# Will this change to a Trainium2 kernel pass its check?

The kernel runs 3 model parts in a row (siglip, confl, internlm) on the 8 cores of one Trainium2 chip. It is written with Tile and Bass and kept as a source tree under src/, which a build step joins into one file. The check builds it, runs it in the instruction-level simulator with the race detector on, and compares the outputs with a reference. The source before the change passes.

## The change

~~~diff
--- a/src/common/sems.py
+++ b/src/common/sems.py
@@ -15,6 +15,7 @@
             setattr(self, n, [tc.alloc_semaphore(f"{n}{h}") for h in range(2)])
         for n in REMOTE:
             setattr(self, n, tc.alloc_semaphore(n, fresh=True))
+        self.val_in = [tc.alloc_semaphore(f"val_in{i}") for i in range(4)]
         self.sends = 0
         self.pieces = {}
         self.gat, self.sct = (self.gat0, self.gat1), ((self.sct00, self.sct01), (self.sct10, self.sct11))
--- a/src/common/warm.py
+++ b/src/common/warm.py
@@ -2,9 +2,6 @@
     zeros = a["sel"][:, 0, 16:17].broadcast_to([128, 512])
     for _ in range(n):
         nc.tensor.matmul(a.f32(bank), a["ident"][:, :], zeros, start=True, stop=True, skip_group_check=True)
-def shift(nc, a, n, bank):
-    for _ in range(n):
-        nc.tensor.matmul(a.f32(bank, 1), a["ident"][:, :], a["sel"][:, 0, 16:17], start=True, stop=True, skip_group_check=True)
 def table(nc, a, func, i):
     nc.scalar.activation(a["junk"][0:1, i : i + 1], a["ident32"][0:1, 0:1], func)
 
--- a/src/internlm/mix.py
+++ b/src/internlm/mix.py
@@ -29,8 +29,8 @@
         for b in range(half * n, half * n + n, 2):
             part, c = divmod(b, plan.VB)
             if b % plan.KB == 0:
-                for which in (0, 100):
-                    t.wait_ge(*stream.at(plan.VAL[b // plan.KB] + which))
+                for ready in plan.loaded(s, stream, b // plan.KB):
+                    t.wait_ge(*ready)
             for i in range(2):
                 last = b % n == n - 2 and i == 1
                 x = t.matmul(out[:, b % n : b % n + 2, :], a[f"v{part}"][:, c // 2, i, :], weights[:, b // 2, i, :, :], start=False, stop=last, skip_group_check=True)
--- a/src/internlm/plan.py
+++ b/src/internlm/plan.py
@@ -1,5 +1,6 @@
 KEY = range(40, 48)
 VAL = range(50, 58)
+POOL = 4
 W = range(60, 66)
 WO = 66
 KB, KQ, VB = 16, 8, 32
@@ -14,11 +15,19 @@
         stream.load(eng, KEY[c], a["kTc"][:, KB * c : KB * c + KB, :].rearrange("p b e -> p (b e)"), src[c, :, :])
 def values(eng, a, stream, ins, chunks):
     for c in chunks:
-        src = ins["internlm_v_past"][KB * c : KB * c + KB].rearrange("(n z) k (p x) e -> z p (n k) (x e)", z=2, x=2)
-        part, lo = divmod(KB * c, VB)
-        for z in range(2):
-            out = a[f"v{part}"][64 * z : 64 * z + 64, lo // 2 : lo // 2 + KB // 2, :, :].rearrange("p n x e -> p n (x e)")
-            stream.load(eng, VAL[c] + 100 * (1 - z), out, src[z])
+        for z, (out, src) in enumerate(pairs(a, ins, c)):
+            stream.load(eng, VAL[c] + 100 * (1 - z), out, src)
+def pairs(a, ins, c):
+    src = ins["internlm_v_past"][KB * c : KB * c + KB].rearrange("(n z) k (p x) e -> z p (n k) (x e)", z=2, x=2)
+    part, lo = divmod(KB * c, VB)
+    for z in range(2):
+        yield a[f"v{part}"][64 * z : 64 * z + 64, lo // 2 : lo // 2 + KB // 2, :, :].rearrange("p n x e -> p n (x e)"), src[z]
+def values_pool(nc, a, s, ins):
+    for c in range(POOL, 8):
+        for out, src in pairs(a, ins, c):
+            nc.gpsimd.dma_start(out=out, in_=src).then_inc(s.val_in[c - POOL], 16)
+def loaded(s, stream, c):
+    return [(s.val_in[c - POOL], 32)] if c >= POOL else [stream.at(VAL[c] + i) for i in (0, 100)]
 def weights(eng, a, stream, ins):
     for i, n in enumerate("qkv"):
         for t in range(2):
--- a/src/prologue.py
+++ b/src/prologue.py
@@ -67,10 +67,6 @@
     iplan.last(nc.sync, a, stream, ins)
     wait(s.gat[0], 6)
     values(3, 4)
-    wait(s.sct[1][1], 6)
-    keys(7, 8)
-    wait(s.gat[1], 7)
-    values(4, 8)
 def columns(nc, a, s, vs, vt, vc):
     ps = a.f32(7, vs.w)
     nc.tensor.wait_ge(s.col_act, 1)
--- a/src/schedule.py
+++ b/src/schedule.py
@@ -10,6 +10,7 @@
 from src.confl import plan as cplan
 from src.confl import qkv as cqkv
 from src.internlm import keys, mix, scores, spread
+from src.internlm import plan as iplan
 from src.internlm import qkv as iqkv
 from src.siglip import attn as sattn
 from src.siglip import chain as schain
@@ -17,7 +18,7 @@
 from src.siglip import start
 ACT = mybir.ActivationFunctionType
 BF = mybir.dt.bfloat16
-def blocks(nc, a, s, stream, vs, vc, full):
+def blocks(nc, a, s, stream, ins, vs, vc, full):
     S, C = (lambda n: a["vecS"][:, vs.col[n] :]), (lambda n: a["vecC"][:, vc.col[n] :])
     C1 = lambda n: C(n)[:, 0:1]
     key = lambda c: keys.chunk(nc, a, s, stream, c, (4, 7))
@@ -127,6 +128,10 @@
     down2(0, 1, {})
     own.seed(nc, a, s, 1, 5, 256)
     up2(1, 0, {2: lambda: got(1, 5, 0.5, True)})
+    nc.scalar.wait_ge(s.sct[1][1], ARRIVE * 6)
+    iplan.keys(nc.scalar, a, stream, ins, (7,))
+    outputs.arrived(nc.scalar, s.yout0, 2)
+    nc.scalar.nop().then_inc(s.fin, 1)
     def last_norm():
         own.average(nc, a, s, 1, 5)
         chain.final(nc, a, s, 1, 5)
@@ -145,8 +150,9 @@
         send()
     mix.scatter(nc, a, s)
     warm(nc, a, 9, 0)
-def tail(nc, a, s, full):
+def tail(nc, a, s, ins, full):
     outputs.send(nc, s, s.yout1, (full[2], a["y1_1"][:, :], 0))
+    iplan.values_pool(nc, a, s, ins)
     table(nc, a, ACT.Exp, 5)
     iqkv.project(nc, a, s, 7)
     iqkv.rotate(nc, a, s)
@@ -170,8 +176,8 @@
         start.run(nc, a, s, stream, a["vecS"][:, vs.col["b_q"] :], lambda: prologue.first_columns(nc, a, s, vs), lambda: prologue.columns(nc, a, s, vs, vt, vc),
                   lambda: prologue.small(nc, a, s, stream, ins))
         prologue.bulk(nc, a, s, stream, ins, pid)
-        blocks(nc, a, s, stream, vs, vc, full)
-        tail(nc, a, s, full)
+        blocks(nc, a, s, stream, ins, vs, vc, full)
+        tail(nc, a, s, ins, full)
         own.rows(nc, a, s, 0, own.place(a, 0, 5, 256))
         mix.values(nc, a, s, stream)
         mix.gather(nc, a, s)
@@ -182,8 +188,6 @@
         outputs.arrived(nc.scalar, s.yout2, 1)
         nc.scalar.nop().then_inc(s.fin3, 1)
         mix.project(nc, a, s, stream, 7)
-        outputs.arrived(nc.sync, s.yout0, 2)
-        nc.sync.nop().then_inc(s.fin, 1)
         exchange.sent(nc, s)
         nc.gpsimd.wait_ge(s.sent0, outputs.ENGINES.bit_count() * 5)
         nc.gpsimd.wait_ge(s.hello, 16)
--- a/src/siglip/attn.py
+++ b/src/siglip/attn.py
@@ -1,5 +1,4 @@
 from src.common import attention, gains, mlp
-from src.common.warm import shift
 from src.siglip import chain, ff, plan, qkv
 from src.siglip.config import D, DH
 def run(nc, a, s, stream):
@@ -7,7 +6,6 @@
     k = lambda hd: a["kT"][:, hd, :]
     v = lambda c, hd: a["V"][:, c, hd * DH : hd * DH + DH]
     mix = lambda hd, h: a["mixT"][0:DH, hd, h * 256 : h * 256 + 256]
-    shift(nc, a, 45, 2)
     for sem in (s.qk_dve, s.qk_act):
         nc.tensor.wait_ge(sem, 2)
     def fill():
~~~

## Review

The change moves the value loads for chunks 4 to 7 onto gpsimd with new semaphores val_in and removes waits on gat and sct from the prologue. Which files does src hold?

~~~text
$ wc -l src/*
    1 src/NAME
  206 src/build.py
   27 src/common/arena.py
   89 src/common/attention.py
   34 src/common/consts.py
   15 src/common/exchange.py
   30 src/common/gains.py
   57 src/common/mlp.py
   24 src/common/outputs.py
   76 src/common/own.py
   61 src/common/plan.py
   29 src/common/rsqrt.py
   20 src/common/sems.py
   13 src/common/split.py
   13 src/common/stream.py
    4 src/common/tokens.py
   32 src/common/vectors.py
    9 src/common/warm.py
   24 src/confl/attn.py
   32 src/confl/chain.py
    5 src/confl/config.py
   72 src/confl/conv.py
   23 src/confl/ff.py
   45 src/confl/plan.py
   73 src/confl/qkv.py
   34 src/confl/tables.py
    3 src/internlm/config.py
   20 src/internlm/keys.py
   59 src/internlm/mix.py
   28 src/internlm/plan.py
   53 src/internlm/qkv.py
   75 src/internlm/scores.py
   27 src/internlm/spread.py
    6 src/main.py
   84 src/prologue.py
  194 src/schedule.py
   37 src/siglip/attn.py
   14 src/siglip/chain.py
    4 src/siglip/config.py
   21 src/siglip/entry.py
   21 src/siglip/ff.py
   28 src/siglip/plan.py
   84 src/siglip/qkv.py
   28 src/siglip/start.py
 1834 total
~~~

The listing shows 44 source files, among them src/schedule.py with 194 lines and src/prologue.py with 84 lines. In which order does src/schedule.py place work in lines 18 to 97?

~~~text
$ cat -n src/schedule.py | sed -n '18,97p'
18	ACT = mybir.ActivationFunctionType
19	BF = mybir.dt.bfloat16
20	def blocks(nc, a, s, stream, vs, vc, full):
21	    S, C = (lambda n: a["vecS"][:, vs.col[n] :]), (lambda n: a["vecC"][:, vc.col[n] :])
22	    C1 = lambda n: C(n)[:, 0:1]
23	    key = lambda c: keys.chunk(nc, a, s, stream, c, (4, 7))
24	    got = lambda h, k, factor, seeded=False: chain.collect(nc, a, s, h, k, factor, seeded)
25	    take = lambda h: chain.handover(nc, a, s, h, 1, 288)
26	    go = lambda h, k: chain.settle(nc, a, s, h, k)
27	    out = lambda h, k: own.launch(nc, a, s, h, k, 256)
28	    keep = lambda h, k: own.save(nc, a, s, h, k, 256)
29	    sattn.run(nc, a, s, stream)
30	    table(nc, a, ACT.Gelu_apprx_tanh, 0)
31	    schain.settle(nc, a, s, 0)
32	    gains.add(nc, s, gains.M, (S("b_up")[:, 0:4], a.f32(7, 4)), (S("b_up")[0:26, 4:5], a.f32(7, 5)[0:26, 4:5]))
33	    own.launch(nc, a, s, 0, 0, 288)
34	    own.save(nc, a, s, 0, 0, 288)
35	    schain.collect(nc, a, s, 1)
36	    fold1 = ff.fold(nc, a, s, stream, "f1", gains.F1, 4, cplan.F1UP, C("b_f1up")[:, 0:4])
37	    warm(nc, a, 3, 2)
38	    schain.settle(nc, a, s, 1)
39	    own.launch(nc, a, s, 1, 0, 288)
40	    exchange.window(nc, s)
41	    own.save(nc, a, s, 1, 0, 288)
42	    fold1()
43	    warm(nc, a, 7, 2)
44	    up_bias = S("b_up")[:, 0:5]
45	    sff.up(nc, a, s, stream, 0, up_bias, {})
46	    tables.loaded(nc, s, stream)
47	    tables.expand(nc, a, s, stream, a["taps"])
48	    cqkv.clear(nc, a, s)
49	    sff.down(nc, a, s, stream, 0, {})
50	    sff.up(nc, a, s, stream, 1, up_bias, {3: lambda: take(0), 4: lambda: go(0, 1)})
51	    sff.down(nc, a, s, stream, 1, {1: lambda: out(0, 1)})
52	    table(nc, a, ACT.Silu, 1)
53	    tables.turn(nc, a, s)
54	    warm(nc, a, 3, 4)
55	    up1 = lambda h, hooks: ff.up(nc, a, s, stream, h, "f1", 10 + 4 * h, 3, C("b_f1up"), cplan.F1UP, hooks)
56	    down1 = lambda h, hooks: ff.down(nc, a, s, stream, h, "f1", 10 + 4 * h, (24 + 4 * h, 20 + 4 * h, 4), cplan.F1DOWN, hooks)
57	    up1(0, {2: lambda: take(1), 3: lambda: go(1, 1)})
58	    down1(0, {0: lambda: out(1, 1)})
59	    nc.tensor.wait_ge(s.tab_dve, 3)
60	    key(0)
61	    cqkv.fold(nc, a, s, stream, C("b_q")[:, 0:3])
62	    nc.tensor.wait_ge(s.up_act, 14)
63	    warm(nc, a, 7, 0)
64	    up1(1, {2: lambda: got(0, 2, 0.5), 3: lambda: go(0, 2)})
65	    down1(1, {})
66	    nc.gpsimd.wait_ge(s.sct[1][1], ARRIVE * 3)
67	    out(0, 2)
68	    own.seed(nc, a, s, 1, 2, 256)
69	    key(1)
70	    got(1, 2, 0.5, True)
71	    go(1, 2)
72	    nc.tensor.wait_ge(s.kt_act, 4)
73	    warm(nc, a, 10, 0)
74	    cqkv.project(nc, a, s, stream, 0, 4, C1)
75	    out(1, 2)
76	    cqkv.rotate(nc, a, s, 0)
77	    warm(nc, a, 4, 5)
78	    cqkv.project(nc, a, s, stream, 1, 4, C1)
79	    table(nc, a, ACT.Exp, 2)
80	    cqkv.rotate(nc, a, s, 1)
81	    keep(1, 2)
82	    nc.gpsimd.wait_ge(s.gat[1], ARRIVE * 4)
83	    outputs.send(nc, s, s.yout0, *((full[0], a[f"y0_{h}"][:, :], h) for h in range(2)))
84	    attn.run(nc, a, s, stream, 8, 4, (32, 28, 4), 3, lambda: conv.fold(nc, a, s, C("b_u")[:, 0:2]))
85	    table(nc, a, ACT.Sigmoid, 3)
86	    go(0, 3)
87	    out(0, 3)
88	    key(2)
89	    keep(0, 3)
90	    got(1, 3, 1.0, True)
91	    go(1, 3)
92	    out(1, 3)
93	    keep(1, 3)
94	    for b in range(4):
95	        mlp.free(nc, s, b)
96	    warm(nc, a, 5, 2)
97	    conv.glu(nc, a, s, stream, 0, 5, C1)
~~~

The listing of src gave src/schedule.py 194 lines, of which the second half holds the places where the change adds its waits and loads. What stands before and after the added scalar wait and the added gpsimd loads, from line 98 on?

~~~text
$ cat -n src/schedule.py | sed -n '98,177p'
98	    warm(nc, a, 4, 2)
99	    conv.glu(nc, a, s, stream, 1, 5, C1)
100	    table(nc, a, ACT.Silu, 4)
101	    nc.tensor.wait_ge(s.kt_act, 6)
102	    conv.taps(nc, a, s)
103	    iqkv.angles(nc, a)
104	    for c in (3, 4):
105	        keys.chunk(nc, a, s, stream, c, (2, 3))
106	    for h in range(2):
107	        own.seed(nc, a, s, h, 4, 256)
108	    nc.tensor.wait_ge(s.kt_act, 10)
109	    conv.norm(nc, a, s, C1)
110	    for j, h in enumerate((1, 0)):
111	        conv.project(nc, a, s, stream, h, (40 + 4 * j, 32 + 2 * j, 8 + 2 * j), {})
112	    ff.fold(nc, a, s, stream, "f2", gains.F2, 2, cplan.F2UP, C("b_f2up")[:, 0:4])()
113	    nc.tensor.wait_ge(s.cv_dve, 4)
114	    for h in (1, 0):
115	        got(h, 4, 1.0, True)
116	        go(h, 4)
117	        out(h, 4)
118	        for c in (5, 6) if h else ():
119	            key(c)
120	        keep(h, 4)
121	    warm(nc, a, 7, 2)
122	    up2 = lambda j, h, hooks: ff.up(nc, a, s, stream, h, "f2", 18 + 4 * j, 6, C("b_f2up"), cplan.F2UP, hooks)
123	    down2 = lambda j, h, hooks, later=None: ff.down(nc, a, s, stream, h, "f2", 18 + 4 * j, (48 + 4 * j, 36 + 4 * j, 12), cplan.F2DOWN, hooks, later)
124	    for t in range(2):
125	        iqkv.fold(nc, a, s, stream, C(f"ilm_g{t}"), t)
126	    up2(0, 1, {})
127	    down2(0, 1, {})
128	    own.seed(nc, a, s, 1, 5, 256)
129	    up2(1, 0, {2: lambda: got(1, 5, 0.5, True)})
130	    def last_norm():
131	        own.average(nc, a, s, 1, 5)
132	        chain.final(nc, a, s, 1, 5)
133	        spread.turn(nc, a, s)
134	    def last_factor():
135	        spread.average(nc, a, s)
136	        spread.factor(nc, a, s)
137	    rest = []
138	    last_norm()
139	    down2(1, 0, {2: last_factor}, rest)
140	    spread.launch(nc, a, s)
141	    key(7)
142	    mix.residual(nc, a, s)
143	    nc.gpsimd.wait_ge(s.gat[1], ARRIVE * 7)
144	    for send in rest:
145	        send()
146	    mix.scatter(nc, a, s)
147	    warm(nc, a, 9, 0)
148	def tail(nc, a, s, full):
149	    outputs.send(nc, s, s.yout1, (full[2], a["y1_1"][:, :], 0))
150	    table(nc, a, ACT.Exp, 5)
151	    iqkv.project(nc, a, s, 7)
152	    iqkv.rotate(nc, a, s)
153	    scores.cached(nc, a, s, lambda: (own.seed(nc, a, s, 0, 5, 256), own.total(nc, a, s, 0, 5, 256)))
154	    scores.softmax(nc, a, s, lambda: own.add(nc, a, s, 0, 5, 256, 0.5))
155	    outputs.arrived(nc.scalar, s.yout1, 1)
156	    nc.scalar.nop().then_inc(s.fin1, 1)
157	def run(tc, ins, outs):
158	    nc = tc.nc
159	    ins = {n: t[(slice(None),) * len(t.shape)] for n, t in ins.items()}
160	    a = Arena(nc, plan.SLAB)
161	    for table in plan.tables():
162	        a.place(table)
163	    s, stream = Sems(tc), Stream(tc)
164	    vs, vc, vt = vectors.Vectors(), vectors.Vectors(), vectors.Vectors()
165	    rows = (outs[0], outs[1][0:256, :], outs[1][256:512, :])
166	    full = [nc.dram_tensor(f"full{i}", list(o.shape), BF) for i, o in enumerate(rows)]
167	    done = {(s.fin, 1): [full[0][:, :]], (s.fin1, 1): [full[2][:, :]], (s.fin3, 1): [full[1][:, :]], (s.fin2, 1): a.listed(None, range(8))}
168	    with tc.tile_critical(name="layers", done=done):
169	        pid = prologue.first(nc, a, s, stream, ins, vs, vc, vt)
170	        start.run(nc, a, s, stream, a["vecS"][:, vs.col["b_q"] :], lambda: prologue.first_columns(nc, a, s, vs), lambda: prologue.columns(nc, a, s, vs, vt, vc),
171	                  lambda: prologue.small(nc, a, s, stream, ins))
172	        prologue.bulk(nc, a, s, stream, ins, pid)
173	        blocks(nc, a, s, stream, vs, vc, full)
174	        tail(nc, a, s, full)
175	        own.rows(nc, a, s, 0, own.place(a, 0, 5, 256))
176	        mix.values(nc, a, s, stream)
177	        mix.gather(nc, a, s)
~~~

Lines 129 to 149 of src/schedule.py show that the added scalar wait falls before last_norm and that the added gpsimd loads follow the send of yout1 in tail. How does src/prologue.py issue the sync loads and waits that the change cuts?

~~~text
$ cat -n src/prologue.py | sed -n '1,80p'
1	from src.common import consts, exchange, gains, vectors
2	from src.common.exchange import ARRIVE
3	from src.confl import plan as cplan
4	from src.internlm import plan as iplan
5	from src.siglip import entry, qkv
6	from src.siglip import plan as splan
7	def first(nc, a, s, stream, ins, vs, vc, vt):
8	    pid = nc.scalar.partition_id()
9	    entry.load(nc, a, s, ins, pid)
10	    splan.vectors(vs, ins)
11	    vectors.load(nc.sync, vs, a["rowS"], s.vec_in, slice(splan.FIRST))
12	    splan.load(nc, a, stream, ins)
13	    consts.make(nc, a, s)
14	    exchange.prepare(nc, s)
15	    cplan.vectors(vc, vt, ins)
16	    iplan.vectors(vc, vt, ins)
17	    cplan.vectors_pid(vc, ins, pid)
18	    vectors.load(nc.sync, vs, a["rowS"], s.vec_in1, slice(splan.FIRST, None))
19	    vectors.load(nc.sync, vt, a["rowT"], s.vec_in3)
20	    vectors.load(nc.sync, vc, a["rowC"], s.vec_in2, slice(-cplan.PIDS))
21	    vectors.load(nc.scalar, vc, a["rowC"], s.vec_in2, slice(-cplan.PIDS, None))
22	    here = nc.sync.partition_id()
23	    nc.tensor.wait_ge(s.con_dve, 1)
24	    return here
25	def first_columns(nc, a, s, vs):
26	    ps = a.f32(7, vs.w)
27	    vectors.columns(nc, a, vs, a["rowS"], ps, (s.vec_in, 16 * splan.FIRST), s.vec_pe, slice(0, 18))
28	    nc.scalar.wait_ge(s.vec_pe, 1)
29	    nc.scalar.copy(a["biasA"][:, :], ps[:, 0:9])
30	    nc.scalar.copy(a["gainA"][:, :], ps[:, 9:18]).then_inc(s.col_act, 1)
31	def small(nc, a, s, stream, ins):
32	    for eng in (nc.scalar, nc.gpsimd):
33	        eng.wait_ge(s.gat[1], ARRIVE)
34	    gains.load(nc.gpsimd, a, s, ins)
35	    splan.load_rows(nc, a, stream, ins)
36	    cplan.load_rows(nc, a, stream, ins)
37	def bulk(nc, a, s, stream, ins, pid):
38	    wait = lambda sem, n: nc.sync.wait_ge(sem, ARRIVE * n)
39	    keys = lambda *r: iplan.keys(nc.sync, a, stream, ins, range(*r))
40	    values = lambda *r: iplan.values(nc.sync, a, stream, ins, range(*r))
41	    wait(s.gat[1], 1)
42	    splan.load_rest(nc, a, s, stream, ins)
43	    cplan.load_first(nc, a, stream, ins)
44	    cplan.load(nc, a, stream, ins, cplan.WO)
45	    cplan.load(nc, a, stream, ins, cplan.PW2)
46	    nc.sync.wait_ge(s.vec_pe, 4)
47	    nc.sync.wait_ge(s.window, 1)
48	    keys(0, 3)
49	    wait(s.sct[0][1], 2)
50	    cplan.load(nc, a, stream, ins, cplan.WQ)
51	    keys(3, 4)
52	    wait(s.sct[1][1], 2)
53	    keys(4, 5)
54	    wait(s.sct[0][1], 3)
55	    keys(5, 7)
56	    wait(s.gat[1], 4)
57	    cplan.load_gated(nc, a, s, ins, pid)
58	    iplan.weights(nc.sync, a, stream, ins)
59	    values(0, 2)
60	    cplan.load_norm(nc, a, s, ins)
61	    wait(s.gat[1], 5)
62	    cplan.load_last(nc.sync, a, stream, ins, cplan.F2UP)
63	    values(2, 3)
64	    wait(s.conv, 1)
65	    cplan.load_last(nc.sync, a, stream, ins, cplan.F2DOWN)
66	    wait(s.sct[1][1], 5)
67	    iplan.last(nc.sync, a, stream, ins)
68	    wait(s.gat[0], 6)
69	    values(3, 4)
70	    wait(s.sct[1][1], 6)
71	    keys(7, 8)
72	    wait(s.gat[1], 7)
73	    values(4, 8)
74	def columns(nc, a, s, vs, vt, vc):
75	    ps = a.f32(7, vs.w)
76	    nc.tensor.wait_ge(s.col_act, 1)
77	    vectors.columns(nc, a, vs, a["rowS"], ps, (s.vec_in1, 16 * (len(vs.loads) - splan.FIRST)), s.vec_pe, slice(18, None))
78	    vectors.keep(nc, ps, a["vecS"][:, 0 : vs.w], (s.vec_pe, 2), s.vec_dve)
79	    for i, (vec, row, sem, out) in enumerate(((vt, "rowT", s.vec_in3, "taps"), (vc, "rowC", s.vec_in2, "vecC"))):
80	        ps = a.f32((2, 4)[i], vec.w)
~~~

The diff hands the value loads of chunks 4 to 7 to semaphores of their own instead of the stream. How does src/common/stream.py count its loads, and does a key load from another engine disturb that count?

~~~text
$ cat -n src/common/stream.py | sed -n '1,13p'
1	RING = 16
2	class Stream:
3	    def __init__(self, tc):
4	        self.ring, self.place = [tc.alloc_semaphore(f"load{i}") for i in range(RING)], {}
5	    def at(self, key):
6	        i = self.place[key]
7	        return self.ring[i % RING], 16 * (i // RING + 1)
8	    def load(self, eng, key, out, in_):
9	        assert key not in self.place, key
10	        i = self.place[key] = len(self.place)
11	        if i >= RING:
12	            eng.wait_ge(self.ring[i % RING], 16 * (i // RING))
13	        eng.dma_start(out=out, in_=in_).then_inc(self.ring[i % RING], 16)
~~~

The value tiles v0 to v3 and the key tile kTc are placed in src/common/plan.py or a neighbour, which is not shown yet. Where do they lie, and who else lies in those bytes?

~~~text
$ cat -n src/common/plan.py | sed -n '1,61p'
1	from concourse import mybir
2	BF, F = mybir.dt.bfloat16, mybir.dt.float32
3	SLAB = 208896
4	def chain(o, end, *items):
5	    out = {}
6	    for name, dtype, *shape in items:
7	        n = 4 if dtype == F else 2
8	        for s in shape[1:]:
9	            n *= s
10	        out[name] = (o, shape, dtype)
11	        o += -(-n // 32) * 32
12	    assert o <= end, (items[0][0], o, end)
13	    return out
14	def constants():
15	    yield chain(0, 2176, ("ident", BF, 128, 128), ("sel", BF, 128, 2, 32), ("gsum", F, 128, 128), ("selg", BF, 4, 128),
16	                ("perm", BF, 128, 128), ("fold", F, 128, 32), ("ident32", F, 128, 128), ("junk", F, 128, 8), ("ones", F, 128, 1), ("parity", F, 128, 2))
17	    yield chain(208352, 208896, ("ones1", F, 1, 128), ("eps", F, 1, 2, 2))
18	    yield chain(2176, 11072, ("biasA", BF, 128, 9), ("gainA", F, 128, 9), ("vecS", F, 128, 64),
19	                ("vecC", F, 128, 64), ("taps", F, 128, 17), ("brow", BF, 4, 8, 288), ("qkvb", F, 128, 6))
20	def owner():
21	    both = lambda name, dtype, n: ((name + "0", dtype, 128, n), (name + "1", dtype, 128, n))
22	    yield chain(11072, 22528, ("xown", F, 128, 2, 288), *both("xn", BF, 288), *both("tmp", F, 288),
23	                *both("hsend", BF, 288), ("st", F, 128, 2, 6), ("mv", F, 128, 2, 2), ("tot", F, 128, 2, 4), ("nw", F, 128, 2, 8),
24	                *both("y0_", BF, 288), *both("y1_", BF, 256), ("y2", BF, 128, 256),
25	                ("selh", BF, 128, 2, 32), ("selgh", BF, 4, 128))
26	def exchange():
27	    both = lambda name, *shape: ((name + "0", BF, *shape), (name + "1", BF, *shape))
28	    yield chain(22528, 55296, *both("hall", 128, 8, 288), *both("part", 128, 2, 1152), *both("recv", 128, 2, 1152), *both("hid", 128, 5, 256))
29	    yield chain(50176, 55296, ("y2all", BF, 128, 8, 256))
30	    yield chain(31744, 40960, ("h1", BF, 128, 9, 512))
31	    yield chain(50176, 55296, ("x64", BF, 64, 1152))
32	def scratch():
33	    yield chain(55296, 67776, ("qT", BF, 128, 2, 512), ("kT", BF, 128, 2, 512), ("V", BF, 128, 4, 144), ("P", BF, 128, 3, 512),
34	                ("PT", BF, 128, 2, 512), ("mixT", BF, 128, 2, 512), ("sm", F, 128, 4, 4))
35	    yield chain(55296, 67776, ("rowS", BF, 1, 5632))
36	    yield chain(67776, 86272, ("cs", BF, 128, 2, 4, 32), ("cexp", BF, 128, 8, 128), ("cosT", BF, 128, 512), ("sinT", BF, 128, 512),
37	                ("swap", BF, 128, 128), ("diag", BF, 128, 15, 128), ("uT", BF, 128, 526), ("qraw", BF, 128, 512), ("kraw", BF, 128, 512),
38	                ("vraw", BF, 128, 2, 256), ("rt", F, 128, 2, 256), ("sig", F, 128, 2, 256), ("cst", F, 128, 4, 6), ("cmv", F, 128, 4, 2),
39	                ("csq", F, 128, 2, 4), ("ctot", F, 128, 2, 4), ("cstall", F, 128, 8, 8), ("cn", BF, 128, 4, 128))
40	    yield chain(68288, 70336, ("inverse", BF, 128, 3, 128))
41	    yield chain(67776, 86272, ("it1", F, 128, 256), ("it2", F, 128, 128), ("rot", F, 128, 128), ("prod", F, 128, 256), ("vT", BF, 128, 128),
42	                ("vN", BF, 128, 128), ("qI", BF, 128, 128, 2), ("sT", F, 128, 256), ("im", F, 128, 6), ("isum", F, 128, 10),
43	                ("iP", F, 128, 2, 129), ("iPz", BF, 128, 2, 2, 2, 64), ("idiag", BF, 128, 2, 128), ("iPT", BF, 128, 2, 64, 2, 2), ("mixI", BF, 128, 2, 128), ("y2o", BF, 128, 256),
44	                ("rms1", F, 128, 1), ("rms", F, 128, 1), ("rscale", F, 128, 1))
45	def weights():
46	    yield chain(86272, 94464, ("normL", BF, 128, 2, 256), ("gcol", BF, 128, 41), ("bcol", BF, 128, 41), ("gain", F, 128, 41))
47	    yield chain(94880, 128480, ("sw_qkv", BF, 128, 3, 9, 144), ("sw_o", BF, 128, 2, 1152), ("sw_up", BF, 128, 9, 538), ("sw_down", BF, 128, 5, 1152))
48	    yield chain(94464, 102656, ("v0", BF, 128, 16, 2, 128))
49	    yield chain(102656, 110848, ("v1", BF, 128, 16, 2, 128))
50	    yield chain(112096, 128480, ("v2", BF, 128, 16, 2, 128), ("v3", BF, 128, 16, 2, 128))
51	    yield chain(128480, 175584, ("cw_f1up", BF, 128, 8, 512), ("cw_f1down", BF, 128, 4, 1024), ("cw_qkv", BF, 128, 3, 8, 128), ("cw_o", BF, 128, 1, 1024),
52	                ("cw_pw1", BF, 128, 2, 8, 128), ("cw_pw2", BF, 128, 1, 1024), ("cw_f2up", BF, 128, 8, 512), ("cw_f2down", BF, 128, 4, 1024))
53	    yield chain(128480, 144864, ("iw_q", BF, 128, 16, 256), ("iw_k", BF, 128, 16, 128), ("iw_v", BF, 128, 16, 128))
54	    yield chain(144864, 153056, ("iw_o", BF, 128, 16, 256))
55	    yield chain(175584, SLAB, ("kTc", BF, 128, 128, 128))
56	    yield chain(191968, 208352, ("rowT", BF, 1, 2048), ("sg_qkv", BF, 128, 3, 9, 144))
57	    yield chain(191968, 201664, ("sg_up", BF, 128, 9, 538))
58	    yield chain(175584, 191968, ("rowC", BF, 1, 4096))
59	def tables():
60	    for part in (constants, owner, exchange, scratch, weights):
61	        yield from part()
~~~

The plan lines place v2 and v3 at 112096 to 128480, inside the sw_qkv to sw_down chain at 94880 to 128480, so overwriting sw_up and sw_down is the first hazard; others are gpsimd order, sct waits on scalar, dropped sync waits, stream ring index, semaphore supply and the removed bank 2 writes. The diff replaces the wait in src/internlm/mix.py at lines 32 to 33 by plan.loaded, on the tensor engine. What reads v0 to v3 there, and what else does mix.py run on gpsimd, scalar and sync?

~~~text
$ cat -n src/internlm/mix.py | sed -n '1,59p'
1	from src.common import exchange, mlp, outputs
2	from src.common.exchange import ARRIVE
3	from src.common.warm import warm
4	from src.internlm import plan
5	from src.internlm.config import B
6	BANKS = (7, 4)
7	OUT = 0
8	def residual(nc, a, s):
9	    mlp.free(nc, s, 2)
10	    nc.tensor.wait_ge(s.y_dve, 3)
11	    nc.tensor.matmul(a.f32(2, 256), a["perm"][:, :], a["y1_1"][:, :], start=True, stop=True).then_inc(s.y2_pe, 1)
12	    nc.scalar.wait_ge(s.y2_pe, 1)
13	    nc.scalar.copy(a["y2"][:, :], a.f32(2, 256)).then_inc(s.y2_act, 1)
14	    s.pieces[2] = (s.y2_act, 1)
15	def columns(a):
16	    return a["recv1"][:, 0:1, 0:256]
17	def scatter(nc, a, s):
18	    nc.gpsimd.wait_ge(s.y2_act, 1)
19	    exchange.scatter(nc, s, columns(a), a["y2"][:, :].unsqueeze(1), s.free)
20	def values(nc, a, s, stream):
21	    t, n = nc.tensor, B // 2
22	    t.wait_ge(s.il_dve, 7)
23	    t.wait_ge(s.il_act, 5)
24	    weights = a["iPT"][:, :, :, :, :].rearrange("p g n x z -> p n x z g")
25	    for half, bank in enumerate(BANKS):
26	        ps, mine = a.f32(bank, 2 * n), slice(half * n, half * n + n)
27	        out = ps.rearrange("p (g b) -> p b g", g=2)
28	        t.matmul(ps.rearrange("p (g b) -> p g b", g=2), a["vN"][:, :], a["idiag"][:, :, mine], start=True, stop=False, skip_group_check=True)
29	        for b in range(half * n, half * n + n, 2):
30	            part, c = divmod(b, plan.VB)
31	            if b % plan.KB == 0:
32	                for which in (0, 100):
33	                    t.wait_ge(*stream.at(plan.VAL[b // plan.KB] + which))
34	            for i in range(2):
35	                last = b % n == n - 2 and i == 1
36	                x = t.matmul(out[:, b % n : b % n + 2, :], a[f"v{part}"][:, c // 2, i, :], weights[:, b // 2, i, :, :], start=False, stop=last, skip_group_check=True)
37	        x.then_inc(s.il_pe, 1)
38	        eng, copy, sem = ((nc.vector, nc.vector.tensor_copy, s.il_dve), (nc.scalar, nc.scalar.copy, s.il_act))[half]
39	        eng.wait_ge(s.il_pe, 9 + half)
40	        copy(a["mixI"][:, :, mine], ps.rearrange("p (g b) -> p g b", g=2)).then_inc(sem, 1)
41	def gather(nc, a, s):
42	    nc.gpsimd.wait_ge(s.il_dve, 8)
43	    nc.gpsimd.wait_ge(s.il_act, 6)
44	    exchange.gather(nc, s, a["hall0"][:, :, 0:256], a["mixI"][:, :, :].rearrange("p g b -> p (g b)"), s.gat[0])
45	def project(nc, a, s, stream, arrived):
46	    t, ps = nc.tensor, a.f32(OUT, 256)
47	    t.wait_ge(*stream.at(plan.WO))
48	    t.wait_ge(s.free, ARRIVE)
49	    t.matmul(ps, a["ident"][:, :], columns(a)[:, 0, :], start=True, stop=False, skip_group_check=True)
50	    warm(nc, a, 10, 1)
51	    t.wait_ge(s.gat[0], ARRIVE * arrived)
52	    for k in range(16):
53	        r, g = divmod(k, 2)
54	        x = t.matmul(ps, a["hall0"][:, r, g * 128 : g * 128 + 128], a["iw_o"][:, k, :], start=False, stop=k == 15, skip_group_check=True)
55	    x.then_inc(s.il_pe, 1)
56	    nc.vector.wait_ge(s.il_pe, 11)
57	    nc.vector.tensor_copy(a["y2o"][:, :], ps).then_inc(s.il_dve, 1)
58	    nc.gpsimd.wait_ge(s.il_dve, 9)
59	    outputs.send_columns(nc, s, a["y2all"], a["y2o"][:, :], s.last)
~~~

The waits on gat and sct in bulk of src/prologue.py are for ARRIVE times n (line 38). Which engine sends the rounds, and what does each wait for first?

~~~text
$ cat -n src/common/own.py | sed -n '1,76p'
1	from concourse import mybir
2	from src.common import exchange
3	from src.common.exchange import ARRIVE
4	from src.common.rsqrt import rsqrt1
5	ALU = mybir.AluOpType
6	BANK = 5
7	BIAS = (0, 1, 4, 5, 6, 7)
8	DIRECT = ((0, 3, 4), (0, 2, 3, 4, 5))
9	HALVED = (2, 5)
10	def place(a, h, k, W):
11	    if k < 0:
12	        return a.f32(h, W)
13	    return a.f32(BANK + h, W) if k in DIRECT[h] else a["xown"][:, h, 0:W]
14	def ones(a, h, k):
15	    return (a["selh"], a["selgh"]) if k in DIRECT[h] and k in HALVED else (a["sel"], a["selg"])
16	def stat(a, h):
17	    return a.bank[BANK + h][:, 500:502]
18	def epsilon(nc, a, h, k, first):
19	    return nc.tensor.matmul(stat(a, h), a["ones1"][:, :], a["eps"][:, int(k > 0), :], start=first, stop=False, skip_group_check=True)
20	def seed(nc, a, s, h, k, W):
21	    t, ps, direct = nc.tensor, a.f32(BANK + h, W), k in DIRECT[h]
22	    t.wait_ge(s.own_dve[h], 2 * k + 2)
23	    t.wait_ge(s.own_act[h], sum(j < k for j in DIRECT[h]))
24	    if direct:
25	        t.matmul(ps, a["ident32"][:, :], a["xown"][:, h, 0:W], start=True, stop=False, skip_group_check=True)
26	    epsilon(nc, a, h, k, not direct)
27	    t.matmul(ps, ones(a, h, k)[1][:, :], a["brow"][:, BIAS[k], 0:W], start=False, stop=False, skip_group_check=True)
28	def total(nc, a, s, h, k, W):
29	    t, ps, recv, sel = nc.tensor, a.f32(BANK + h, W), a[f"recv{h}"], ones(a, h, k)[0]
30	    for u in range(2):
31	        t.wait_ge(s.sct[h][u], ARRIVE * (k + 1))
32	        for g in range(4):
33	            i = t.matmul(ps[32 * g : 32 * g + 32, :], sel[:, u, :], recv[:, u, g * W : g * W + W], start=False, stop=u == 1, skip_group_check=True)
34	    i.then_inc(s.own_pe[h], 1)
35	def add(nc, a, s, h, k, W, factor):
36	    v, x = nc.vector, a["xown"][:, h, 0:W]
37	    v.drain()
38	    v.wait_ge(s.own_pe[h], 2 * k + 2)
39	    if k not in DIRECT[h]:
40	        v.scalar_tensor_tensor(x, a.f32(BANK + h, W), factor, x, ALU.mult, ALU.add)
41	        v.drain()
42	def update(nc, a, s, h, k, W, factor=1.0):
43	    add(nc, a, s, h, k, W, factor)
44	    rows(nc, a, s, h, place(a, h, k, W))
45	def rows(nc, a, s, h, x):
46	    v, st, mv = nc.vector, a["st"][:, h, :], a["mv"][:, h, :]
47	    v.bn_stats(st, x)
48	    v.drain()
49	    v.bn_aggr(mv, st)
50	    v.drain()
51	    v.scalar_tensor_tensor(mv[:, 1:2], mv[:, 0:1], mv[:, 0:1], mv[:, 1:2], ALU.mult, ALU.add).then_inc(s.own_dve[h], 1)
52	def average(nc, a, s, h, k):
53	    nc.tensor.wait_ge(s.own_dve[h], 2 * k + 3)
54	    nc.tensor.matmul(stat(a, h), a["gsum"][:, :], a["mv"][:, h, :], start=False, stop=True, skip_group_check=True).then_inc(s.own_pe[h], 1)
55	def moments(nc, a, s, h, k):
56	    v, ps, tot = nc.vector, stat(a, h), a["tot"][:, h, :]
57	    v.wait_ge(s.own_pe[h], 2 * k + 3)
58	    v.tensor_scalar(tot[:, 2:3], ps[:, 0:1], ps[:, 0:1], ps[:, 1:2], ALU.mult, ALU.subtract)
59	    return ps[:, 0:1], rsqrt1(v, tot[:, 2:3], a["nw"][:, h, :])
60	def normalize(nc, a, s, h, k, W):
61	    mean, r = moments(nc, a, s, h, k)
62	    nc.vector.drain()
63	    nc.vector.tensor_scalar(a[f"xn{h}"][:, 0:W], place(a, h, k, W), mean, r, ALU.subtract, ALU.mult)
64	    turn(nc, a, s, h, W)
65	def turn(nc, a, s, h, W):
66	    v, xn, K = nc.vector, a[f"xn{h}"][:, 0:W], W // 32
67	    v.drain()
68	    v.transpose(a[f"hsend{h}"][:, 0:W].rearrange("p (c t) -> p c t", c=K), xn.rearrange("p (q c) -> p c q", c=K)).then_inc(s.own_dve[h], 1)
69	def save(nc, a, s, h, k, W):
70	    nc.scalar.wait_ge(s.own_dve[h], 2 * k + 4)
71	    nc.scalar.copy(a["xown"][:, h, 0:W], place(a, h, k, W)).then_inc(s.own_act[h], 1)
72	def launch(nc, a, s, h, k, W, hold=True):
73	    nc.gpsimd.wait_ge(s.own_dve[h], 2 * k + 4)
74	    exchange.gather(nc, s, a[f"hall{h}"][:, :, 0:W], a[f"hsend{h}"][:, 0:W], s.gat[h])
75	    if hold:
76	        exchange.sent(nc, s)
~~~

The down2 call of src/schedule.py runs through src/confl/ff.py into src/common/mlp.py, where the scatter sends counted in sct probably stand. Which engine issues these sends?

~~~text
$ cat -n src/common/mlp.py | sed -n '1,57p'
1	from concourse import mybir
2	from src.common import exchange, tokens
3	from src.common.exchange import ARRIVE
4	ACT = mybir.ActivationFunctionType
5	def up(nc, a, s, h, n, K, w, sizes, func, bias, arrived, loaded, hooks):
6	    t, hall, hid = nc.tensor, a[f"hall{h}"], a[f"hid{h}"]
7	    t.wait_ge(s.gat[h], ARRIVE * arrived)
8	    t.wait_ge(*loaded)
9	    for m, rows in enumerate(sizes):
10	        ps = a.f32((n + m) % 2, 256)
11	        free(nc, s, (n + m) % 2)
12	        if n + m > 1:
13	            t.wait_ge(s.up_act, n + m - 1)
14	        for c in range(K):
15	            i = t.matmul(ps[0:rows, :], w(c, m), tokens.half(hall, c), start=c == 0, stop=c == K - 1)
16	        i.then_inc(s.up_pe, 1)
17	        nc.scalar.wait_ge(s.up_pe, n + m + 1)
18	        nc.scalar.activation(hid[0:rows, m, :], ps[0:rows, :], func, bias=bias(m)[0:rows, 0:1]).then_inc(s.up_act, 1)
19	        hooks.get(m, lambda: None)()
20	def pieces(D):
21	    return [(u, lo, min(512, D - lo)) for u in range(2) for lo in range(0, D, 512)]
22	def free(nc, s, bank):
23	    if bank in s.pieces:
24	        nc.tensor.wait_ge(*s.pieces.pop(bank))
25	def steps(nc, a, s, h, n, D, lhs, sizes, w, ready, loaded, dve=(), later=None, banks=(2, 3)):
26	    t, part, count = nc.tensor, a[f"part{h}"], len(pieces(D)) // 2
27	    def copied(q):
28	        mine = sum(p in dve for p in range(q))
29	        return n[1] + q - mine, n[2] + mine
30	    def step(q, u, lo, cols):
31	        if q == 0:
32	            t.wait_ge(*loaded)
33	        bank = banks[(n[0] + q) % len(banks)]
34	        free(nc, s, bank)
35	        ps, on_dve = a.f32(bank, cols), q in dve
36	        s.pieces[bank] = (s.dn_dve, copied(q + 1)[1]) if on_dve else (s.dn_act, copied(q + 1)[0])
37	        for m, rows in enumerate(sizes):
38	            if q == 0 or (u == 1 and lo == 0):
39	                t.wait_ge(*ready[m] if q == 0 else ready[-1])
40	            i = t.matmul(ps, lhs(m, u), w[0:rows, m, lo : lo + cols], start=m == 0, stop=m == len(sizes) - 1)
41	        i.then_inc(s.dn_pe, 1)
42	        eng = nc.vector if on_dve else nc.scalar
43	        eng.wait_ge(s.dn_pe, n[0] + q + 1)
44	        out = part[:, u, lo : lo + cols]
45	        (eng.tensor_copy(out, ps) if on_dve else eng.copy(out, ps)).then_inc(s.dn_dve if on_dve else s.dn_act, 1)
46	        if q % count == count - 1:
47	            send = lambda: scatter(nc, a, s, h, u, D, copied(q + 1))
48	            send() if later is None else later.append(send)
49	    return [lambda q=q, p=p: step(q, *p) for q, p in enumerate(pieces(D))]
50	def down(todo, hooks):
51	    for q, step in enumerate(todo):
52	        step()
53	        hooks.get(q, lambda: None)()
54	def scatter(nc, a, s, h, u, D, copies):
55	    nc.gpsimd.wait_ge(s.dn_act, copies[0])
56	    nc.gpsimd.wait_ge(s.dn_dve, copies[1])
57	    exchange.scatter(nc, s, a[f"recv{h}"][:, u : u + 1, 0:D], a[f"part{h}"][:, u : u + 1, 0:D], s.sct[h][u])
~~~

gpsimd sends the scatters, and steps start each bank with start=True on its first matmul. Bank 2 lost its early writes by shift. Does src/common/attention.py start each product in bank 2 with start=True, or does it lean on earlier writes?

~~~text
$ cat -n src/common/attention.py | sed -n '1,80p'
1	from concourse import mybir
2	ALU = mybir.AluOpType
3	ACT = mybir.ActivationFunctionType
4	AX = mybir.AxisListType
5	COMBOS = 8
6	SCORES = (0, 1, 3)
7	PV = ((2, 2), (4, 7))
8	def score(nc, a, s, n, i, q, k):
9	    if n + i > 2:
10	        nc.tensor.wait_ge(s.at_e, n + i - 2)
11	    nc.tensor.matmul(a.f32(SCORES[i % 3]), q(i % 2, i // 2), k(i % 2), start=True, stop=True).then_inc(s.at_s, 1)
12	def peak(nc, a, s, n, i):
13	    nc.vector.wait_ge(s.at_s, n + i + 1)
14	    nc.vector.tensor_reduce(a["sm"][:, i % 4, 0:1], a.f32(SCORES[i % 3]), AX.X, ALU.max, negate=True).then_inc(s.at_m, 1)
15	def power(nc, a, s, n, i):
16	    sm = a["sm"][:, i % 4, :]
17	    nc.scalar.wait_ge(s.at_m, n + i + 1)
18	    if n + i > 2:
19	        nc.scalar.wait_ge(s.at_t, n + i - 2)
20	    nc.scalar.activation(a["P"][:, i % 3, :], a.f32(SCORES[i % 3]), ACT.Exp, bias=sm[:, 0:1], accum_out=sm[:, 1:2]).then_inc(s.at_e, 1)
21	def scale(nc, a, s, n, i):
22	    sm, last = a["sm"][:, i % 4, :], i == COMBOS - 1
23	    nc.vector.wait_ge(s.at_e, n + i + 1)
24	    nc.vector.reciprocal(sm[:, 2:3], sm[:, 1:2]).then_inc(s.at_r, 1)
25	    eng = nc.vector if last else nc.gpsimd
26	    if last:
27	        eng.drain()
28	        eng.wait_ge(s.at_p, n + i)
29	    else:
30	        eng.wait_ge(s.at_r, n + i + 1)
31	    if n + i > 2:
32	        eng.wait_ge(s.at_t, n + i - 2)
33	    eng.tensor_scalar(a["inverse"][:, i % 3, :], a["ident"][:, :], sm[:, 2:3], None, ALU.mult).then_inc(s.at_p, 1)
34	def turn(nc, a, s, n, i):
35	    t, P, ps = nc.tensor, a["P"][:, i % 3, :], a.f32(5 + i % 2)
36	    t.wait_ge(s.at_p, n + i + 1)
37	    if n + i > 1:
38	        t.wait_ge(s.at_c, n + i - 1)
39	    for c in range(4):
40	        x = t.matmul(ps[:, c * 128 : c * 128 + 128], P[:, c * 128 : c * 128 + 128], a["inverse"][:, i % 3, :], start=True, stop=True, skip_group_check=True)
41	    x.then_inc(s.at_t, 1)
42	def keep(nc, a, s, n, i):
43	    nc.scalar.wait_ge(s.at_t, n + i + 1)
44	    if n + i > 1:
45	        nc.scalar.wait_ge(s.at_v, n + i - 1)
46	    nc.scalar.copy(a["PT"][:, i % 2, :], a.f32(5 + i % 2)).then_inc(s.at_c, 1)
47	def region(a, i, dh, rows):
48	    lo, col = rows * (i % 2), 0 if rows or i // 4 else 256 * (i % 2)
49	    return a.bank[PV[i // 4][i % 2]][lo : lo + dh, col : col + 256]
50	def weigh(nc, a, s, n, i, v, dh, rows):
51	    nc.tensor.wait_ge(s.at_c, n + i + 1)
52	    c0 = (i // 2 % 2) * 128
53	    po = region(a, i, dh, rows)[:, c0 : c0 + 128]
54	    for c in range(4):
55	        x = nc.tensor.matmul(po, v(c, i % 2), a["PT"][:, i % 2, c * 128 : c * 128 + 128], start=c == 0, stop=c == 3, skip_group_check=True)
56	    x.then_inc(s.at_v, 1)
57	def out(nc, a, s, n, i, mix, bias, dh, rows):
58	    nc.vector.wait_ge(s.at_v, n + max(i, 3) + 1)
59	    nc.vector.tensor_scalar(mix(i % 2, i // 4), region(a, i, dh, rows), bias(i % 2), None, ALU.add).then_inc(s.at_x, 1)
60	def run(nc, a, s, n, q, k, v, mix, bias, dh, rows, fill, between):
61	    score(nc, a, s, n, 0, q, k)
62	    peak(nc, a, s, n, 0)
63	    power(nc, a, s, n, 0)
64	    for i in (1, 2):
65	        score(nc, a, s, n, i, q, k)
66	        peak(nc, a, s, n, i)
67	    for i in range(COMBOS + 2):
68	        if i + 1 < COMBOS:
69	            power(nc, a, s, n, i + 1)
70	        if i < COMBOS:
71	            scale(nc, a, s, n, i)
72	        if i == 0:
73	            fill()
74	        if i == 6:
75	            for j in (2, 3):
76	                out(nc, a, s, n, j, mix, bias, dh, rows)
77	        if i + 3 < COMBOS:
78	            score(nc, a, s, n, i + 3, q, k)
79	            peak(nc, a, s, n, i + 3)
80	        if 0 < i <= COMBOS:
~~~

Attention starts each bank 2 product with start=True, so the removed writes carry nothing there. v2 and v3 lie over sw_up and sw_down; which lines of src read or write those weight tiles, and where are v2 and v3 named?

~~~text
$ grep -rnE 'sw_up|sw_down|sw_o\b|a\[f"v\{|"v[0-3]"|a\[f"sw_|a\[f"\{|tile\]' src
src/internlm/mix.py:36:                x = t.matmul(out[:, b % n : b % n + 2, :], a[f"v{part}"][:, c // 2, i, :], weights[:, b // 2, i, :, :], start=False, stop=last, skip_group_check=True)
src/internlm/plan.py:20:            out = a[f"v{part}"][64 * z : 64 * z + 64, lo // 2 : lo // 2 + KB // 2, :, :].rearrange("p n x e -> p n (x e)")
src/common/gains.py:9:            eng.dma_start(out=a[tile][:, lo : lo + k], in_=ins[name.format(letter)].rearrange("(p c) -> p c", c=k)).then_inc(s.norm_in, 16)
src/common/plan.py:47:    yield chain(94880, 128480, ("sw_qkv", BF, 128, 3, 9, 144), ("sw_o", BF, 128, 2, 1152), ("sw_up", BF, 128, 9, 538), ("sw_down", BF, 128, 5, 1152))
src/common/plan.py:48:    yield chain(94464, 102656, ("v0", BF, 128, 16, 2, 128))
src/common/plan.py:49:    yield chain(102656, 110848, ("v1", BF, 128, 16, 2, 128))
src/common/plan.py:50:    yield chain(112096, 128480, ("v2", BF, 128, 16, 2, 128), ("v3", BF, 128, 16, 2, 128))
src/siglip/ff.py:11:    gains.bias(nc, a, s, gains.M, a.f32(7, 5), columns(a["sw_up"]), [(m, FF[m]) for m in parts], done)
src/siglip/ff.py:21:    mlp.down(mlp.steps(nc, a, s, h, (12 + 6 * h, 8 + 6 * h, 4), D, lhs, FF, a["sw_down"], ready, stream.at(plan.DOWN)), hooks)
src/siglip/attn.py:31:    gains.scale(nc, a, s, gains.M, lambda c: a["sg_up"][:, c, :], lambda c: a["sw_up"][:, c, :])
src/siglip/attn.py:37:    return mlp.steps(nc, a, s, h, (6 * h, 4 * h, 2 * h), D, lhs, [128, 128], a["sw_o"], ready, stream.at(plan.WO), (1, 4), banks=(2, 3, 0, 1))
src/siglip/plan.py:25:    put(WO, a["sw_o"][0:DH, :, :], g("w_o").rearrange("(h p) n -> p h n", p=DH))
src/siglip/plan.py:26:    put(UP, a["sw_up"][:, :, :], rows(g("w_up"), 9))
src/siglip/plan.py:27:    put(DOWN, a["sw_down"][:, 0:4, :], rows(g("w_down")[0:512, :], 4))
src/siglip/plan.py:28:    put(DOWN_T, a["sw_down"][0:26, 4, :], g("w_down")[512:538, :])
src/siglip/qkv.py:11:    for n in ("sw_o", "qT", "kT", "mixT"):
src/siglip/qkv.py:13:        n in ("sw_o", "mixT") and x.then_inc(s.zero, 1)
~~~

The grep shows sw_up and sw_down used in src/siglip and laid under v2 and v3; mix.py line 36 reads v tiles on the tensor engine. Left unread: descriptor space of the gpsimd queue, the share of semaphores given to kernels, and the rules of done. Does the changed kernel pass the check?

## Verdict

1. Change: sync drops KEY 7 and VAL 4 to 7; scalar loads KEY 7 and signals fin; gpsimd loads the values on val_in; shift goes.
2. v2/v3 (112096 to 128480) overlap sw_up and sw_down. Sync waited for gat[1] 7; gpsimd makes that wait at schedule.py 143, before the loads. Its scatters also waited for the copies of the siglip products (mlp.py 55-56).
3. Each val_in takes two gpsimd loads of 16; mix.py waits for 32, so both must land.
4. KEY 7 occupies 204256 to 208352; rowT and sg_qkv end at 191968+4096+7776=203840. Scalar keeps the sct[1][1] 6 wait; Stream.load waits for the slot's previous load, so the ring stays ordered.
5. Deadlock: got(1,5) already needs sct[1][1] round 6 (own.py 31). The yout0 sends precede it on gpsimd (schedule.py 83). The new gpsimd loads stand after line 149 and before mix.gather, which mix.values feeds; they wait for no value reader.
6. fin: scalar makes the same arrived wait as before, then increments.
7. shift: attention.py 55 and mlp.py 40 restart bank 2 with start=True.
8. Open, weighed low: descriptor space, semaphore supply, rules of done. The weightiest risk, step 2, is closed.

Forecast: passes.

## The check

~~~text
tile_stack_siglip_confl_internlm.py: 42 modules, 1676 lines
Relative error of output 0 in the simulator: 3.753e-03
Relative error of output 1 in the simulator: 5.231e-03
Relative error of output 2 in the simulator: 6.570e-03
1 passed
~~~

## What the pass rests on

The check printed 1 passed, with relative errors from 3.753e-03 to 6.570e-03. The change rests on the tensor wait for val_in, since the value loads of chunks 4 to 7 left the ring. Without that wait for chunks 4 to 7, does the check report a race or a bad read?

In src/internlm/mix.py the tensor engine reads v2 and v3 in matmuls over chunks 4 to 7, and gpsimd fills these tiles by loads that raise val_in by 16 each, two per chunk. The wait for 32 is the order found in the lines read between the landing of those loads and the matmuls; a gpsimd instruction issued earlier does not show that its load has landed. Without it the writes and reads of v2 and v3 are unordered, and the race detector should likely report a data race.

~~~diff
--- a/src/internlm/plan.py
+++ b/src/internlm/plan.py
@@ -27,7 +27,7 @@
         for out, src in pairs(a, ins, c):
             nc.gpsimd.dma_start(out=out, in_=src).then_inc(s.val_in[c - POOL], 16)
 def loaded(s, stream, c):
-    return [(s.val_in[c - POOL], 32)] if c >= POOL else [stream.at(VAL[c] + i) for i in (0, 100)]
+    return [] if c >= POOL else [stream.at(VAL[c] + i) for i in (0, 100)]
 def weights(eng, a, stream, ins):
     for i, n in enumerate("qkv"):
         for t in range(2):
~~~

Data race: the race detector likely raises RaceCondition between a gpsimd load into v2 or v3 and a tensor matmul of mix.values; a read check on bytes of sw_up or sw_down is the less likely message.

~~~text
tile_stack_siglip_confl_internlm.py: 42 modules, 1676 lines
E   concourse.bass_interp.WorkerRaceCondition: Worker process crashed during simulation: 1 (exit code 1), 3 (exit code 1), 4 (exit code 1), 5 (exit code 1), 6 (exit code 1), 8 (exit code 1)
E   Worker 1 raised bass_rust.RaceCondition: Single-core race (core 0)
E   READ(timed_kernel/v2_198) without proper synchronization with prior op WRITE(timed_kernel/v2_198) that updates val_in0 to 16, but this READ only waited on val_in0 >= 0. The prior op is SDMA packets on SWDGE queue 0 (qPoolDynamic) engines 0,1,2,3,4,5,6,7,8,9,10,11,12,13,14,15 (#10 on engine 0).
E   Prior Instruction I-4203 :  PL DMACopy out=[dt.bfloat16@timed_kernel/v2_198_set:[[4096, 64], [256, 8], [1, 256]]] in=[dt.bfloat16@internlm_v_past_set+1048576:[[256, 64], [32768, 8], [1, 256]]] queue=qPoolDynamic mode=Copy oob_is_err=True cce_op=AluOpType.bypass single_packet=False ant_dge_precooked=False  update:S[val_in0]+=16 layer=timed_kernel
E   Current Instruction I-4685 :  PE Matmult out=[dt.float32@bank4_set:[[512, 128], [1, 2], [64, 2]]] in=[dt.bfloat16@timed_kernel/iPT_182_set+128:[[512, 128], [1, 2], [256, 2]], dt.bfloat16@timed_kernel/v2_198_set:[[4096, 128], [1, 128]]] start_tensor_calc=False stop_tensor_calc=False tile_size=(128, 128) tile_position=(0, 0)  layer=timed_kernel
E   Prior WRITE AP: PhysicalAccessPattern(ap=[[4096, 64], [256, 8], [1, 256]], offset=0, dtype=dt.bfloat16, dynamic_ap_info=None, memref='timed_kernel/v2_198', memsetref='timed_kernel/v2_198_set', shape_register=None, bass_ap=None)
E   Current READ AP: PhysicalAccessPattern(ap=[[4096, 128], [1, 128]], offset=0, dtype=dt.bfloat16, dynamic_ap_info=None, memref='timed_kernel/v2_198', memsetref='timed_kernel/v2_198_set', shape_register=None, bass_ap=None)
E   Shadow view of prior WRITE:1923
E   Shadow view of current READ:2438
E   Prior Instruction Traceback:
E     File "test_sim_stack_siglip_confl_internlm.py", line 1161, in test_tile_stack_siglip_confl_internlm
E       _rtest()
E     File "test_sim_stack_siglip_confl_internlm.py", line 867, in test_tile_stack_siglip_confl_internlm
E       _ret = tile_stack_siglip_confl_internlm_kernel(tc, ins, outs)
E     File "src/main.py:6, in tile_stack_siglip_confl_internlm_kernel
E       schedule__run(tc, ins, outs)
E     File "src/schedule.py:180, in schedule__run
E       schedule__tail(nc, a, s, ins, full)
E     File "src/schedule.py:155, in schedule__tail
E       internlm_plan__values_pool(nc, a, s, ins)
E     File "src/internlm/plan.py:28, in internlm_plan__values_pool
E       nc.gpsimd.dma_start(out=out, in_=src).then_inc(s.val_in[c - internlm_plan__POOL], 16)
E   Current Instruction Traceback:
E     File "test_sim_stack_siglip_confl_internlm.py", line 1161, in test_tile_stack_siglip_confl_internlm
E       _rtest()
E     File "test_sim_stack_siglip_confl_internlm.py", line 867, in test_tile_stack_siglip_confl_internlm
E       _ret = tile_stack_siglip_confl_internlm_kernel(tc, ins, outs)
E     File "src/main.py:6, in tile_stack_siglip_confl_internlm_kernel
E       schedule__run(tc, ins, outs)
E     File "src/schedule.py:182, in schedule__run
E       internlm_mix__values(nc, a, s, stream)
E     File "src/internlm/mix.py:36, in internlm_mix__values
E       x = t.matmul(out[:, b % n : b % n + 2, :], a[f"v{part}"][:, c // 2, i, :], weights[:, b // 2, i, :, :], start=False, stop=last, skip_group_check=True)
E   caused by RuntimeError: in instruction I-4685: OpDebugInfo(OpDebugInfoData { op_name: None, tensorizer_id: None, filename: Some("tile_stack_siglip_confl_internlm.py"), lineno: Some(1173), bass_funcname: Some("internlm_mix__values"), kernel_name: Some("test_tile_stack_siglip_confl_internlm:timed_kernel"), 
E   (The other workers' errors are in this exception's `raised`, and on stderr.)
1 failed
~~~

## Why

In the changed kernel, gpsimd loads value chunks 4 to 7 into v2 and v3, and each of a chunk's two loads raises its val_in semaphore by 16. In src/internlm/mix.py the tensor engine waits for 32 before the first matmul on that chunk, and this version passed. With that wait removed, worker 1 raised RaceCondition: a matmul read v2 having waited on val_in0 >= 0, while the prior gpsimd load raises it to 16. The runs do not isolate the gat[1] wait on gpsimd ahead of the loads, the move of key chunk 7 and fin to scalar, or the removal of shift. In the source before the change and in the version that passed, the matmuls on each value chunk came after waits covering both its loads; without those waits for chunks 4 to 7, the check failed.

Read before the verdict: src/schedule.py:18-97, src/schedule.py:98-177, src/prologue.py:1-80, src/common/stream.py:1-13, src/common/plan.py:1-61, src/internlm/mix.py:1-59, src/common/own.py:1-76, src/common/mlp.py:1-57, src/common/attention.py:1-80.
